# Will this change to a Trainium2 kernel pass its check?

The kernel runs 3 model parts in a row (switch, bloom560, glmedge) on the 8 cores of one Trainium2 chip. It is written with Tile and Bass and kept as a source tree under src/, which a build step joins into one file. The check builds it, runs it in the instruction-level simulator with the race detector on, and compares the outputs with a reference. The source before the change passes.

## The change

~~~diff
--- a/src/bloom/inputs.py
+++ b/src/bloom/inputs.py
@@ -3,11 +3,10 @@
 from src.common.linear import accumulate, evacuate
 from src.common.stream import Load, matrix
 BL_LOADS = [
-    Load("bl_wo", "sw.proj", matrix("bloom560_w_o"), 4, (0, 4)),
-    Load("bl_wo", "experts", matrix("bloom560_w_o"), 4, (4, 8)),
+    Load("bl_wo", "experts", matrix("bloom560_w_o"), 4),
     Load("bl_up", "experts", matrix("bloom560_w_up"), 2),
     Load("bl_down", "bl.qkv", matrix("bloom560_w_down"), 4, (0, 12)),
-    Load("bl_down", "bl.hot", matrix("bloom560_w_down"), 4, (12, 16)),
+    Load("bl_down", "bl.proj", matrix("bloom560_w_down"), 4, (12, 16)),
 ]
 def clear_folded(env, b):
     for key, slot in (("tail", "bl_tail"), ("ga", "bl_ga"), ("ba", "bl_ba")):
--- a/src/bloom/mlp.py
+++ b/src/bloom/mlp.py
@@ -64,7 +64,7 @@
 def odd_half(env, b, n):
     part = slice(n * 512, (n + 1) * 512)
     return b["link"].to_all(env.g["all"][:, part], b["y1"][0:HALF, part], [0, 1])
-def even_tokens(env, b):
+def even_tokens(env, b, home):
     for f in range(AHEAD, KF):
         up(env, b, f, of_both(b, False), lambda h: h[:, 2:4, :][:, ::-1, :])
         if f == AHEAD:
@@ -73,6 +73,7 @@
                 fold(env, i, "act")
     env.nc.scalar.preload_act_table_set(EXP_LN)
     b["link"].run(odd_half(env, b, 1))
+    b["link"].run(home())
     return sums(env, b, False, 0)
 def last_sums(env, b):
     sums(env, b, False, 1)()
--- a/src/bloom/output.py
+++ b/src/bloom/output.py
@@ -2,6 +2,10 @@
 from src.common.exchange import root_stores
 from src.common.kinds import P
 from src.common.order import by_place
+def clear(env, b, g):
+    g["y"] = env.sb("gl_y")
+    env.nc.gpsimd.memset(g["y"][:], 0.0)
+    env.nc.gpsimd.memset(b["every"][HALF:P, :, 512:1024], 0.0)
 def parts(env, b):
     (odd, _), (even, _) = by_place(env.outs[1], "i r d")
     return {"odd": (b["every"][0:HALF, :, :], b["y1"][0:HALF, :], odd)} | {
--- a/src/bloom/plan.py
+++ b/src/bloom/plan.py
@@ -38,6 +38,6 @@
     Slot("bl_theirs", (D,), "bl.hot", "gl.out"),
     Slot("bl_from", (D,), "bl.proj", "gl.out"),
     Slot("bl_y1", (D,), "bl.hot", "gl.out"),
-    Slot("bl_y1_every", (8, D), "bl.proj", "gl.out"),
+    Slot("bl_every", (8, D), "sw.combine", "gl.out"),
 ]
 
--- a/src/bloom/project.py
+++ b/src/bloom/project.py
@@ -4,8 +4,8 @@
 from src.common.kinds import ACT, ALU
 from src.common.linear import accumulate, halves, keep_warm
 def open_link(env, b, g):
-    b["pair"], b["from"], b["every"] = env.sb("bl_pair"), env.sb("bl_from"), env.sb("bl_y1_every")
-    env.nc.gpsimd.memset(b["every"][64:128, :, 512:1024], 0.0)
+    b["pair"], b["from"] = env.sb("bl_pair"), env.sb("bl_from")
+    g["all"], g["parts"] = env.sb("gl_all"), env.sb("gl_parts")
     b["link"] = Link(env, [b["pair"][:, 1].rearrange("p k t -> p (k t)"), b["from"][:], g["all"][:], g["parts"][:, :, :],
                            b["every"][:, :, :], g["y"][:, :, :]], 12, tied=False)
 def project_out(env, b):
--- a/src/bloom/qkv.py
+++ b/src/bloom/qkv.py
@@ -1,11 +1,12 @@
-from src.bloom.config import KQ
+from src.bloom.config import KQ, NEW
 from src.common.exchange import Link
 from src.common.kinds import F32, P
 from src.common.linear import evacuate, two_turns
 PARTS = ((0, 1), (1, 3), (3, 6))
 def open_share(env, t, b):
-    b["hall"], t["every"] = [env.sb(f"bl_hall{part}") for part in range(len(PARTS))], env.sb("sw_y0_every")
-    b["share"] = Link(env, [*(tile[:].rearrange("p r k t -> p r (k t)") for tile in b["hall"]), t["every"][:, :, :]],
+    b["hall"], b["every"] = [env.sb(f"bl_hall{part}") for part in range(len(PARTS))], env.sb("bl_every")
+    t["every"] = b["every"][:, :, 0:NEW]
+    b["share"] = Link(env, [*(tile[:].rearrange("p r k t -> p r (k t)") for tile in b["hall"]), t["every"]],
                       len(PARTS) + 1, stream="bloom")
 def share(env, t, b):
     link = b["share"]
@@ -13,7 +14,7 @@
                                 b["ht"][:, first:last, :].rearrange("p k t -> p (k t)"), "repeat", "R p x -> S p R x")
                  for tile, (first, last) in zip(b["hall"], PARTS)]:
         mark()
-    link.run(link.to_root(t["every"][:, :, :], t["y0"][:]))
+    link.run(link.to_root(t["every"], t["y0"][:]))
     link.close()
 class Projections:
     def __init__(self, env, b):
--- a/src/common/attention.py
+++ b/src/common/attention.py
@@ -87,7 +87,7 @@
         if step.finish:
             step.finish(self.bank)
             self.bank = None
-    def run(self, extra):
+    def run(self, extra, late=()):
         n, self.bank = len(self.units), None
         self.scores(0)
         for i in range(n + 5):
@@ -97,6 +97,8 @@
                 self.softmax(i)
             if i < len(extra):
                 extra[i]()
+            if n <= i < n + len(late):
+                late[i - n]()
             if n <= i < n + 3:
                 self.idle(2 if i == n else 1)
             if 3 <= i < n + 3:
--- a/src/common/exchange.py
+++ b/src/common/exchange.py
@@ -1,6 +1,7 @@
 from concourse.bass import Dst, RemoteDMATransfer, Src
 from src.common.kinds import GROUPS
 from src.common.routes import CROSSING, ENGINE_PAIRS, FAN_ENGINES, arms, engines_between, peer_of, rank_of, reach
+RING = 13
 class Link:
     def __init__(self, env, buffers, count=1, stream=None, tied=True):
         self.env = env
@@ -9,7 +10,6 @@
         self.cc = self.guard.__enter__()
         self.sems = list(self.cc.sems)
     def close(self):
-        assert not self.sems
         self.guard.__exit__(None, None, None)
     def take(self, count=1):
         taken, self.sems = self.sems[:count], self.sems[count:]
--- a/src/glm/inputs.py
+++ b/src/glm/inputs.py
@@ -1,9 +1,9 @@
 from src.common.stream import Load, matrix
 GL_LOADS = [
     Load("gl_gate", "bl.qkv", matrix("glmedge_w_gate"), 4),
-    Load("gl_up", "bl.proj", matrix("glmedge_w_up"), 4, (0, 12)),
+    Load("gl_up", "bl.proj", matrix("glmedge_w_up"), 4, (0, 8)),
+    Load("gl_up", "bl.hot", matrix("glmedge_w_up"), 4, (8, 16)),
     Load("gl_down", "bl.hot", matrix("glmedge_w_down"), 2, (0, 4)),
     Load("gl_down", "gl.hidden", matrix("glmedge_w_down"), 2, (4, 6)),
 ]
-GL_FIRST = [Load("gl_up", "bl.hot", matrix("glmedge_w_up"), 4, (12, 16))]
 
--- a/src/glm/output.py
+++ b/src/glm/output.py
@@ -2,9 +2,6 @@
 from src.common.kinds import ALU, F32, P
 from src.common.linear import accumulate
 from src.glm.config import OUT
-def clear(env, g):
-    g["all"], g["parts"], g["y"] = (env.sb(f"gl_{n}") for n in ("all", "parts", "y"))
-    env.nc.gpsimd.memset(g["y"][:], 0.0)
 def spread(env, b, g):
     return b["link"].broadcast(g["parts"][:], g["part"][:], "rearrange", "R p (S n) -> S p R n")
 def total(env, g):
--- a/src/glm/plan.py
+++ b/src/glm/plan.py
@@ -16,6 +16,6 @@
     Slot("gl_part", (D,), "gl.down", "gl.out"),
     Slot("gl_parts", (8, OUT), "bl.proj", "gl.out"),
     Slot("gl_sum", (OUT,), "gl.out", "gl.out"),
-    Slot("gl_y", (8, OUT), "bl.proj", "gl.out"),
+    Slot("gl_y", (8, OUT), "bl.attn", "gl.out"),
 ]
 
--- a/src/schedule.py
+++ b/src/schedule.py
@@ -28,7 +28,7 @@
          "bl.cold", "gl.hidden", "gl.down", "bl.last", "gl.out"]
 def run(tc, ins, outs):
     slots = COMMON_SLOTS + SW_SLOTS + BL_SLOTS + GL_SLOTS + attention_slots("sw") + attention_slots("bl")
-    env = Env(tc, ins, outs, slots, ORDER, sw_inputs.SW_LOADS + gl_inputs.GL_FIRST + bl_inputs.BL_LOADS + gl_inputs.GL_LOADS)
+    env = Env(tc, ins, outs, slots, ORDER, sw_inputs.SW_LOADS + bl_inputs.BL_LOADS + gl_inputs.GL_LOADS)
     with tc.manual_schedule():
         switch(env)
         bloom(env)
@@ -57,25 +57,23 @@
     bl_inputs.alibi(env, b)
     env.enter("sw.attn")
     t["v"] = env.sb("sw_v")
-    sw_attend.attend(env, t, sw_qkv.values(env, t))
+    sw_attend.attend(env, t, sw_qkv.values(env, t), sw_route.busiest(env, t))
     sw_attend.swap(env, t)
     env.enter("sw.proj")
+    sw_route.load_most(env, t)
     env.vec.turn(LATE, late, "v_late")
-    keep_warm(env, 3, "wide")
-    sw_route.busiest(env, t)
     sw_route.setup(env, t)
     keep_warm(env, 5)
     sw_project.project_out(env, t)
+    sw_combine.more_rounds(env, t)
     first = sw_experts.one_round(env, t, meanwhile=lambda: while_tokens_travel(env))
     env.enter("sw.combine")
-    sw_combine.more_rounds(env, t)
     bl_qkv.open_share(env, t, b)
-    keep_warm(env, 13, "wide")
+    keep_warm(env, 9, "wide")
     sw_combine.output(env, t, first, bl_norm.watch_first(env, t))
 def while_tokens_travel(env):
-    sw_route.turn_pickers(env, env.t)
     bl_inputs.load_rows(env, env.b)
-    keep_warm(env, 10)
+    keep_warm(env, 5)
     bl_inputs.fold(env, env.b)
 def bloom(env):
     t, b = env.t, env.b
@@ -90,23 +88,23 @@
     env.enter("bl.attn")
     bl_attend.open_swap(env, b)
     sw_combine.store(env, t)
+    bl_output.clear(env, b, env.g)
     bl_attend.attend(env, b, rest_of_v)
     bl_attend.swap(env, b)
+    env.enter("bl.proj")
+    bl_project.open_link(env, b, env.g)
     keep_warm(env, 12)
-    env.enter("bl.proj")
-    gl_output.clear(env, env.g)
-    bl_project.open_link(env, b, env.g)
     bl_project.project_out(env, b)
     env.enter("bl.hot")
     bl_mlp.odd_tokens(env, b)
     env.enter("bl.cold")
-    b["use"] = bl_mlp.even_tokens(env, b)
+    b["use"] = bl_mlp.even_tokens(env, b, lambda: bl_output.home(env, b, "odd"))
 def glm(env):
     b, g = env.b, env.g
     env.enter("gl.hidden")
     gl_prep.turn(env, g)
     b["use"]()
-    b["link"].run(bl_mlp.swap(b, False, 0), bl_output.home(env, b, "odd"))
+    b["link"].run(bl_mlp.swap(b, False, 0))
     gl_prep.scales(env, g)
     bl_output.store(env, b, "odd")
     gl_hidden.hidden(env, g)
--- a/src/switch/attend.py
+++ b/src/switch/attend.py
@@ -1,12 +1,12 @@
 import concourse.bass as bass
 from src.common.attention import Pipeline, Step, Unit
-from src.common.exchange import Link
+from src.common.exchange import RING, Link
 from src.common.kinds import P
 def prepare(env, t):
     t["mix_t"], t["mix_in"] = env.sb("sw_mix_t"), env.sb("sw_mix_in")
-    t["swap"] = Link(env, [t["mix_in"][:]])
+    t["swap"] = Link(env, [t["mix_in"][:]], RING)
     env.nc.gpsimd.memset(t["mix_t"][64:128, :, :], 0.0)
-def attend(env, t, extra):
+def attend(env, t, extra, late):
     nc = env.nc
     mix_t = t["mix_t"]
     def flip(i):
@@ -28,7 +28,7 @@
                     bias[:, first - P * i:first - P * i + 1024], 1024, head)
     steps = [Step([unit(i, head) for head in range(2 if i < 4 else 1)], flip(i), finish(i) if i % 4 == 3 else None)
              for i in range(8)]
-    Pipeline(env, "sw", steps).run(extra)
+    Pipeline(env, "sw", steps).run(extra, late)
 def swap(env, t):
     t["swap"].broadcast(t["mix_in"][:], t["mix_t"][:], "rearrange", "R p S t -> S p R t")()
     t["swap"].close()
--- a/src/switch/combine.py
+++ b/src/switch/combine.py
@@ -2,15 +2,16 @@
 from src.common.order import by_place
 from src.switch.config import ROUNDS, SLOTS
 from src.switch.experts import gather, one_round
-from src.switch.route import next_round
+from src.switch.route import to_round
 def more_rounds(env, t):
     with env.tc.If(t["most_here"] > SLOTS):
         for _ in range(ROUNDS - 1):
-            next_round(env, t)
+            to_round(env, t, 1)
             gather(env, t, t["x2"], *one_round(env, t))
+        to_round(env, t, 1 - ROUNDS)
 def output(env, t, first, then):
     t["y0"] = env.sb("sw_y0")
     gather(env, t, t["y0"], *first, then)
 def store(env, t):
-    root_stores(env, [(out, t["every"][part, :, :]) for out, part in by_place(env.outs[0], "i r d")])
+    root_stores(env, [(out, t["every"][part, :, :]) for out, part in by_place(env.outs[0], "r i d")])
 
--- a/src/switch/experts.py
+++ b/src/switch/experts.py
@@ -3,6 +3,7 @@
 from src.common.linear import accumulate, evacuate, halves
 from src.common.pipe import Job, Pipe
 from src.switch.config import D, EXPERTS, KD, KF, SLOTS, STACK
+from src.switch.route import turn_pickers
 COLS = EXPERTS * SLOTS
 HALF = SLOTS // STACK
 def dispatch(env, t):
@@ -70,6 +71,7 @@
     t["back"] = [env.sb(f"sw_back{j}") for j in range(STACK)]
     t["home"] = [env.sb(f"sw_home{j}" if meanwhile else f"sw_home_more{j}") for j in range(STACK)]
     dispatch(env, t)
+    turn_pickers(env, t)
     if meanwhile:
         env.w.open("experts", env.arrived(t["in"]))
         meanwhile()
--- a/src/switch/inputs.py
+++ b/src/switch/inputs.py
@@ -6,7 +6,7 @@
     Load("sw_gate", "start", matrix("switch_w_gate", 0), 2),
     Load("sw_up", "start", matrix("switch_w_up", 0), 2),
     Load("sw_down", "start", matrix("switch_w_down", 0), 3, (0, 6)),
-    Load("sw_down", "experts", matrix("switch_w_down", 0), 3, (6, 12)),
+    Load("sw_down", "sw.proj", matrix("switch_w_down", 0), 3, (6, 12)),
 ]
 def load_tokens(env, t):
     nc = env.nc
--- a/src/switch/plan.py
+++ b/src/switch/plan.py
@@ -30,17 +30,16 @@
     Slot("sw_h2", (D,), "sw.proj", "sw.combine"),
     Slot("sw_gates", (8, EXPERTS), "sw.norm", "sw.combine"),
     Slot("sw_gown", (EXPERTS,), "sw.norm", "sw.combine"),
-    Slot("sw_each", (EXPERTS,), "sw.proj", "sw.combine"),
-    Slot("sw_by_core", (16,), "sw.proj", "sw.combine"),
-    Slot("sw_mask", (8, EXPERTS), "sw.proj", "sw.combine"),
+    Slot("sw_each", (EXPERTS,), "sw.attn", "sw.combine"),
+    Slot("sw_by_core", (16,), "sw.attn", "sw.combine"),
+    Slot("sw_mask", (8, EXPERTS), "sw.attn", "sw.combine"),
     Slot("sw_mown", (EXPERTS,), "sw.proj", "sw.combine"),
-    Slot("sw_most", (2,), "sw.proj", "sw.combine", "f32"),
-    Slot("sw_rounds", (1,), "sw.proj", "sw.combine", "i32"),
+    Slot("sw_most", (2,), "sw.attn", "sw.combine", "f32"),
+    Slot("sw_rounds", (1,), "sw.attn", "sw.combine", "i32"),
     Slot("sw_pos", (EXPERTS,), "sw.proj", "sw.combine", "f32"),
     Slot("sw_pick", (SLOT_COLS,), "sw.proj", "sw.combine"),
     Slot("sw_gpick", (STACK, 128), "sw.proj", "sw.combine"),
     Slot("sw_gpick_t", (STACK, 128), "sw.proj", "sw.combine"),
-    Slot("sw_gpick_t_more", (STACK, 128), "sw.combine", "sw.combine"),
     Slot("sw_out", (8, KD * SLOTS), "sw.proj", "sw.combine"),
     Slot("sw_in", (8, KD * SLOTS), "sw.proj", "sw.combine"),
     Slot("sw_gate", (KD, F), "sw.norm", "sw.combine"),
@@ -50,8 +49,7 @@
     Slot("sw_act", (SLOT_COLS,), "sw.proj", "sw.combine", "f32", bufs=4),
     *(Slot(f"sw_back{j}", (D,), "sw.proj", "sw.combine") for j in range(STACK)),
     *(Slot(f"sw_home{j}", (D,), "sw.proj", "sw.combine") for j in range(STACK)),
-    *(Slot(f"sw_home_more{j}", (D,), "sw.combine", "sw.combine") for j in range(STACK)),
+    *(Slot(f"sw_home_more{j}", (D,), "sw.proj", "sw.proj") for j in range(STACK)),
     Slot("sw_y0", (D,), "sw.combine", "bl.attn"),
-    Slot("sw_y0_every", (8, D), "sw.combine", "bl.attn"),
 ]
 
--- a/src/switch/route.py
+++ b/src/switch/route.py
@@ -1,26 +1,27 @@
 from src.common.kinds import ALU, AX, BF16, F32, P, bcast
-from src.common.linear import keep_warm
 from src.switch.config import EXPERTS, SLOTS, STACK
 FAR = 4096.0
 def busiest(env, t):
     nc = env.nc
-    t["mask"], each, t["most"] = env.sb("sw_mask"), env.sb("sw_each"), env.sb("sw_most")
-    nc.vector.tensor_scalar(out=t["mask"][:], in0=t["gates"][:], scalar1=0.0, scalar2=None, op0=ALU.not_equal)
-    with nc.allow_low_precision("counts up to 8"):
-        nc.vector.reduce_sum(out=each[:], in_=t["mask"][:].rearrange("p n e -> p e n"), axis=AX.X)
-    ps = env.ps("low", [P, EXPERTS], F32)
-    nc.tensor.matmul(ps[:], lhsT=env.consts.block[:], rhs=each[:], start=True, stop=True)
-    keep_warm(env, 4, "wide")
-    nc.vector.reduce_max(out=t["most"][:, 0:1], in_=ps[:], axis=AX.X)
-    flat = env.sb("sw_by_core")
-    nc.vector.tensor_copy(out=flat[:, 0:1], in_=t["most"][:, 0:1])
-    row = env.ps("low", [P, P], F32)
-    nc.tensor.matmul(row[0:1, :], lhsT=flat[:, 0:1], rhs=env.consts.ident[:], start=True, stop=True)
-    keep_warm(env, 2, "wide")
-    nc.vector.reduce_max(out=t["most"][0:1, 1:2], in_=row[0:1, :], axis=AX.X)
-    t["rounds"] = env.sb("sw_rounds")
-    nc.vector.tensor_copy(out=t["rounds"][0:1, :], in_=t["most"][0:1, 1:2])
-    t["most_here"] = nc.values_load(t["rounds"][0:1, 0:1], min_val=0, max_val=P)
+    t["mask"], t["each"], t["most"], t["flat"], t["rounds"] = (
+        env.sb("sw_" + n) for n in ("mask", "each", "most", "by_core", "rounds"))
+    def mask():
+        nc.vector.tensor_scalar(out=t["mask"][:], in0=t["gates"][:], scalar1=0.0, scalar2=None, op0=ALU.not_equal)
+        with nc.allow_low_precision("counts up to 8"):
+            nc.vector.reduce_sum(out=t["each"][:], in_=t["mask"][:].rearrange("p n e -> p e n"), axis=AX.X)
+    def by_core():
+        ps = env.ps("mid", [P, EXPERTS], F32)
+        nc.tensor.matmul(ps[:], lhsT=env.consts.block[:], rhs=t["each"][:], start=True, stop=True)
+        nc.vector.reduce_max(out=t["most"][:, 0:1], in_=ps[:], axis=AX.X)
+        nc.vector.tensor_copy(out=t["flat"][:, 0:1], in_=t["most"][:, 0:1])
+    def most():
+        row = env.ps("mid", [P, P], F32)
+        nc.tensor.matmul(row[0:1, :], lhsT=t["flat"][:, 0:1], rhs=env.consts.ident[:], start=True, stop=True)
+        nc.vector.reduce_max(out=t["most"][0:1, 1:2], in_=row[0:1, :], axis=AX.X)
+        nc.vector.tensor_copy(out=t["rounds"][0:1, :], in_=t["most"][0:1, 1:2])
+    return [mask, by_core, most]
+def load_most(env, t):
+    t["most_here"] = env.nc.values_load(t["rounds"][0:1, 0:1], min_val=0, max_val=P)
 def places(env, t):
     nc = env.nc
     t["mown"], t["pos"] = env.sb("sw_mown"), env.sb("sw_pos")
@@ -39,8 +40,8 @@
         out=gpick[:].rearrange("p j (e c) -> p e j c", e=EXPERTS),
         in0=pick[:].rearrange("p (e j c) -> p e j c", e=EXPERTS, j=STACK),
         in1=t["gown"][:].unsqueeze(2).unsqueeze(3).broadcast_to([P, EXPERTS, STACK, SLOTS // STACK]), op=ALU.mult)
-def turn_pickers(env, t, more=""):
-    t["gpick_t"] = env.sb("sw_gpick_t" + more)
+def turn_pickers(env, t):
+    t["gpick_t"] = env.sb("sw_gpick_t")
     flipped = env.ps("low", [P, STACK, P], BF16)
     for j in range(STACK):
         env.nc.tensor.transpose(flipped[:, j, :], t["gpick"][:, j, :], env.consts.ident[:])
@@ -50,8 +51,7 @@
     for n in ("pick", "gpick"):
         t[n] = env.sb("sw_" + n)
     pickers(env, t)
-def next_round(env, t):
-    env.nc.vector.tensor_scalar(out=t["pos"][:], in0=t["pos"][:], scalar1=-float(SLOTS), scalar2=None, op0=ALU.add)
+def to_round(env, t, step):
+    env.nc.vector.tensor_scalar(out=t["pos"][:], in0=t["pos"][:], scalar1=-float(SLOTS) * step, scalar2=None, op0=ALU.add)
     pickers(env, t)
-    turn_pickers(env, t, "_more")
 
~~~

## Review

The change moves slots, loads, the routing counts, the shared every tile and the home transfer of the odd half. The diff alone does not show how stages follow each other. The question for src/schedule.py is in which order env.enter, the loads, the links and the three models stand before the change.

~~~text
$ cat -n src/schedule.py | sed -n '1,80p'
1	from src.bloom import attend as bl_attend
2	from src.bloom import inputs as bl_inputs
3	from src.bloom import mlp as bl_mlp
4	from src.bloom import norm as bl_norm
5	from src.bloom import output as bl_output
6	from src.bloom import project as bl_project
7	from src.bloom import qkv as bl_qkv
8	from src.bloom.plan import BL_SLOTS
9	from src.common.env import Env
10	from src.common.linear import keep_warm
11	from src.common.plan import COMMON_SLOTS, attention_slots
12	from src.common.vectors import LATE
13	from src.glm import down as gl_down
14	from src.glm import hidden as gl_hidden
15	from src.glm import inputs as gl_inputs
16	from src.glm import output as gl_output
17	from src.glm import prep as gl_prep
18	from src.glm.plan import GL_SLOTS
19	from src.switch import attend as sw_attend
20	from src.switch import combine as sw_combine
21	from src.switch import experts as sw_experts
22	from src.switch import inputs as sw_inputs
23	from src.switch import project as sw_project
24	from src.switch import qkv as sw_qkv
25	from src.switch import route as sw_route
26	from src.switch.plan import SW_SLOTS
27	ORDER = ["sw.norm", "sw.qkv", "sw.attn", "sw.proj", "sw.combine", "bl.norm", "bl.qkv", "bl.attn", "bl.proj", "bl.hot",
28	         "bl.cold", "gl.hidden", "gl.down", "bl.last", "gl.out"]
29	def run(tc, ins, outs):
30	    slots = COMMON_SLOTS + SW_SLOTS + BL_SLOTS + GL_SLOTS + attention_slots("sw") + attention_slots("bl")
31	    env = Env(tc, ins, outs, slots, ORDER, sw_inputs.SW_LOADS + gl_inputs.GL_FIRST + bl_inputs.BL_LOADS + gl_inputs.GL_LOADS)
32	    with tc.manual_schedule():
33	        switch(env)
34	        bloom(env)
35	        glm(env)
36	    env.close()
37	def switch(env):
38	    t, b = env.t, env.b
39	    env.enter("sw.norm")
40	    sw_inputs.load_tokens(env, t)
41	    sw_inputs.load_attention(env, t)
42	    env.find_core()
43	    env.consts.first()
44	    sw_inputs.load_tables(env, t)
45	    sw_inputs.load_own(env, t)
46	    late = env.vec.load(LATE, "v_late_rows")
47	    env.w.open("start")
48	    sw_qkv.norm(env, t)
49	    sw_qkv.gained_weights(env, t)
50	    env.consts.rest()
51	    sw_attend.prepare(env, t)
52	    bl_inputs.clear_folded(env, b)
53	    bl_inputs.load_folded(env, b)
54	    env.enter("sw.qkv")
55	    sw_qkv.project(env, t)
56	    env.consts.orders()
57	    bl_inputs.alibi(env, b)
58	    env.enter("sw.attn")
59	    t["v"] = env.sb("sw_v")
60	    sw_attend.attend(env, t, sw_qkv.values(env, t))
61	    sw_attend.swap(env, t)
62	    env.enter("sw.proj")
63	    env.vec.turn(LATE, late, "v_late")
64	    keep_warm(env, 3, "wide")
65	    sw_route.busiest(env, t)
66	    sw_route.setup(env, t)
67	    keep_warm(env, 5)
68	    sw_project.project_out(env, t)
69	    first = sw_experts.one_round(env, t, meanwhile=lambda: while_tokens_travel(env))
70	    env.enter("sw.combine")
71	    sw_combine.more_rounds(env, t)
72	    bl_qkv.open_share(env, t, b)
73	    keep_warm(env, 13, "wide")
74	    sw_combine.output(env, t, first, bl_norm.watch_first(env, t))
75	def while_tokens_travel(env):
76	    sw_route.turn_pickers(env, env.t)
77	    bl_inputs.load_rows(env, env.b)
78	    keep_warm(env, 10)
79	    bl_inputs.fold(env, env.b)
80	def bloom(env):
~~~

schedule.py shows ORDER and the switch stage. The remaining question is how bloom and glm order the links, the stores and the clear before the change.

~~~text
$ cat -n src/schedule.py | sed -n '80,122p'
80	def bloom(env):
81	    t, b = env.t, env.b
82	    env.enter("bl.norm")
83	    bl_norm.first_norm(env, t, b)
84	    bl_qkv.share(env, t, b)
85	    bl_inputs.spread_rows(env, b)
86	    keep_warm(env, 18)
87	    env.enter("bl.qkv")
88	    rest_of_v = bl_qkv.project(env, b)
89	    bl_norm.residual(env, t, b)
90	    env.enter("bl.attn")
91	    bl_attend.open_swap(env, b)
92	    sw_combine.store(env, t)
93	    bl_attend.attend(env, b, rest_of_v)
94	    bl_attend.swap(env, b)
95	    keep_warm(env, 12)
96	    env.enter("bl.proj")
97	    gl_output.clear(env, env.g)
98	    bl_project.open_link(env, b, env.g)
99	    bl_project.project_out(env, b)
100	    env.enter("bl.hot")
101	    bl_mlp.odd_tokens(env, b)
102	    env.enter("bl.cold")
103	    b["use"] = bl_mlp.even_tokens(env, b)
104	def glm(env):
105	    b, g = env.b, env.g
106	    env.enter("gl.hidden")
107	    gl_prep.turn(env, g)
108	    b["use"]()
109	    b["link"].run(bl_mlp.swap(b, False, 0), bl_output.home(env, b, "odd"))
110	    gl_prep.scales(env, g)
111	    bl_output.store(env, b, "odd")
112	    gl_hidden.hidden(env, g)
113	    bl_output.even_half(env, b)
114	    env.enter("gl.down")
115	    gl_down.down(env, g)
116	    shares_there = gl_output.spread(env, b, g)
117	    env.enter("bl.last")
118	    bl_mlp.last_sums(env, b)
119	    shares_there()
120	    env.enter("gl.out")
121	    gl_output.total(env, g)
122	    bl_output.last(env, b, g)
~~~

The change removes an assertion in Link.close and takes 13 semaphores for one swap. The question for src/common/exchange.py is how semaphores are taken, waited for and released.

~~~text
$ cat -n src/common/exchange.py | sed -n '1,64p'
1	from concourse.bass import Dst, RemoteDMATransfer, Src
2	from src.common.kinds import GROUPS
3	from src.common.routes import CROSSING, ENGINE_PAIRS, FAN_ENGINES, arms, engines_between, peer_of, rank_of, reach
4	class Link:
5	    def __init__(self, env, buffers, count=1, stream=None, tied=True):
6	        self.env = env
7	        self.guard = env.tc.collective(replica_groups=GROUPS, shared_outs=buffers, sems=count, stream=stream,
8	                                       alternate_barrier_sems=not tied)
9	        self.cc = self.guard.__enter__()
10	        self.sems = list(self.cc.sems)
11	    def close(self):
12	        assert not self.sems
13	        self.guard.__exit__(None, None, None)
14	    def take(self, count=1):
15	        taken, self.sems = self.sems[:count], self.sems[count:]
16	        assert len(taken) == count, "open the link with more semaphores"
17	        return taken
18	    def broadcast(self, dst, src, kind, pattern):
19	        (sem,) = self.take()
20	        count = self.cc.remote_dma_broadcast_einops(dst, src, remote_sem=sem, **{kind: pattern})
21	        return lambda: self.cc.wait_inc(sem, count, acquire=[dst])
22	    def run(self, *steps):
23	        for arm in arms(self.env):
24	            for send, _ in steps:
25	                send(arm)
26	        for _, mark in steps:
27	            mark()
28	    def to_peer(self, dst, src):
29	        (sem,) = self.take()
30	        def send(arm):
31	            peer, mask = peer_of(arm)
32	            self.cc.remote_dma(dst, src, remote_sem=sem, pid=peer.pnc, routing_id=peer.rid, dma_engine_mask=mask)
33	        return send, lambda: self.cc.wait_inc(sem, 16, acquire=[dst])
34	    def to_all(self, dst, src, senders):
35	        (sem,) = self.take()
36	        rows = src.shape[0]
37	        def send(arm):
38	            if rank_of(arm) in senders:
39	                first = senders.index(rank_of(arm)) * rows
40	                self.cc.remote_dma_fused(fan_out(arm, sem, dst[first:first + rows], src))
41	        return send, lambda: self.cc.wait_inc(sem, len(senders) * FAN_ENGINES, acquire=[dst])
42	    def to_root(self, every, mine):
43	        (sem,) = self.take()
44	        def send(arm):
45	            root, mask = reach(arm, 0)
46	            self.cc.remote_dma(every[:, rank_of(arm), :], mine, remote_sem=sem, pid=root.pnc, routing_id=root.rid,
47	                               dma_engine_mask=mask)
48	            if not rank_of(arm):
49	                self.cc.wait_inc(sem, sum(engines_between(r, 0) for r in range(8)), acquire=[every])
50	        return send, lambda: None
51	def root_stores(env, stores):
52	    for arm in arms(env):
53	        if not rank_of(arm):
54	            for out, src in stores:
55	                env.nc.gpsimd.dma_start(out=out, in_=src)
56	def fan_out(arm, recv, slot, src):
57	    near, far = ([pair for pair in ENGINE_PAIRS if bool(pair & CROSSING) == crosses] for crosses in (False, True))
58	    sends = []
59	    for to in range(8):
60	        core, _ = reach(arm, to)
61	        mask = (near if to // 4 == rank_of(arm) // 4 else far).pop()
62	        sends.append(RemoteDMATransfer(srcs=[Src(src)], dma_engine_mask=mask,
63	                                       dsts=[Dst(slot, rid=core.rid, pnc=core.pnc, write_sem=recv.sem)]))
64	    return sends
~~~

Link line 12 asserts that no semaphore is left. The hazards are overlap in bl_every, gpick_t after the rounds, the 13 swap semaphores and byte fit. The question is what gather reads.

~~~text
$ cat -n src/switch/experts.py | sed -n '1,78p'
1	from src.common.exchange import Link
2	from src.common.kinds import ACT, ALU, F32, P
3	from src.common.linear import accumulate, evacuate, halves
4	from src.common.pipe import Job, Pipe
5	from src.switch.config import D, EXPERTS, KD, KF, SLOTS, STACK
6	COLS = EXPERTS * SLOTS
7	HALF = SLOTS // STACK
8	def dispatch(env, t):
9	    out = t["out"][:].rearrange("p e (k s) -> p k e s", k=KD)
10	    for k in range(0, KD, 2):
11	        ps = env.ps("low" if k == 2 else "mid", [P, 2, COLS], F32)
12	        for i in range(2):
13	            accumulate(env, ps[:, i, :], [(t["h2"][:, (k + i) * P:(k + i + 1) * P], t["pick"][:])])
14	        evacuate(env, out[:, k:k + 2, :, :], ps[:].rearrange("p k (e s) -> p k e s", e=EXPERTS), "act" if k == 2 else "dve")
15	    link = Link(env, [t["in"][:]])
16	    link.broadcast(t["in"][:], t["out"][:], "rearrange", "R p S x -> S p R x")()
17	    link.close()
18	RING = ["mid", "low", "mid", "low"]
19	def hidden_jobs(env, t, acts):
20	    nc = env.nc
21	    inp = t["in"][:].rearrange("p r (k s) -> p k r s", k=KD)
22	    def job(f):
23	        def product(bank):
24	            for i, w in enumerate((env.w["sw_gate"], env.w["sw_up"])):
25	                _, last = accumulate(env, bank[:, i * COLS:(i + 1) * COLS].rearrange("p (r s) -> p r s", r=8), (
26	                    (w[:, k, f * P:(f + 1) * P], inp[:, k, :, :]) for k in range(KD)))
27	            return last
28	        def relu(bank, i):
29	            return nc.scalar.activation(out=acts[i % len(RING)][:], in_=bank[:, 0:COLS], func=ACT.Relu)
30	        def times(bank, i):
31	            g, u = (x.rearrange("p (r j c) -> p r j c", r=8, j=STACK)
32	                    for x in (acts[i % len(RING)][:], bank[:, COLS:2 * COLS]))
33	            out = t["hid"][:, f, :].rearrange("p (j r c) -> p r j c", j=STACK, r=8)
34	            return nc.vector.tensor_tensor(out=out, in0=g, in1=u, op=ALU.mult)
35	        return Job(product, [("act", relu), ("dve", times)])
36	    return [job(f) for f in range(KF)]
37	def result_jobs(env, t, pipe):
38	    def job(j, n):
39	        part = slice(n * 384, (n + 1) * 384)
40	        def product(bank):
41	            pairs = [(t["hid"][:, f, j * P:(j + 1) * P], env.w["sw_down"][:, f, part]) for f in range(KF)]
42	            if j == n == 0:
43	                return pipe.sum_behind(bank[:, 0:384], pairs, "dve", 1, 0)
44	            return accumulate(env, bank[:, 0:384], pairs)[1]
45	        on = "act" if n else "dve"
46	        return Job(product, [(on, lambda bank, i: evacuate(env, t["back"][j][:, part], bank[:, 0:384], on))],
47	                   finishes=(t["back"][j],))
48	    return [job(j, n) for j in range(STACK) for n in range(2)]
49	def mlp(env, t):
50	    acts = [env.sb("sw_act") for _ in RING]
51	    tiles = [t["hid"], t["in"], *t["back"], *acts, *(env.w["sw_" + n] for n in ("gate", "up", "down"))]
52	    pipe = Pipe(env, "experts", RING, tiles)
53	    pipe.run(hidden_jobs(env, t, acts) + result_jobs(env, t, pipe))
54	    link = Link(env, [home[:] for home in t["home"]], STACK)
55	    for mark in [link.broadcast(home[:], back[:], "rearrange", "R (S c) d -> S (R c) d")
56	                 for home, back in zip(t["home"], t["back"])]:
57	        mark()
58	    link.close()
59	def gather(env, t, out, home, gpick_t, then=lambda n: None):
60	    def product(ps, n):
61	        accumulate(env, ps[:], ((gpick_t[:, j, :], home[j][:, n * 384:(n + 1) * 384]) for j in range(STACK)))
62	    def add(ps, n):
63	        part = slice(n * 384, (n + 1) * 384)
64	        env.nc.vector.tensor_tensor(out=out[:, part], in0=ps[:], in1=t["x2"][:, part], op=ALU.add)
65	        then(n)
66	    halves(env, D, product, add)
67	def one_round(env, t, meanwhile=None):
68	    for n in ("out", "in", "hid"):
69	        t[n] = env.sb("sw_" + n)
70	    t["back"] = [env.sb(f"sw_back{j}") for j in range(STACK)]
71	    t["home"] = [env.sb(f"sw_home{j}" if meanwhile else f"sw_home_more{j}") for j in range(STACK)]
72	    dispatch(env, t)
73	    if meanwhile:
74	        env.w.open("experts", env.arrived(t["in"]))
75	        meanwhile()
76	    mlp(env, t)
77	    assert HALF == 16
78	    return t["home"], t["gpick_t"]
~~~

gather line 59 takes the tile that one_round line 78 returned. The routing counts move into the attention tail. The question for src/common/attention.py is which PSUM banks and engines the steps of Pipeline use.

~~~text
$ cat -n src/common/attention.py | sed -n '1,80p'
1	from dataclasses import dataclass
2	from typing import Any, Callable
3	from src.common.kinds import ACT, ALU, BF16, F32, P, bcast
4	HEAD = 64
5	@dataclass
6	class Unit:
7	    q: Any
8	    k: Callable
9	    v: Callable
10	    bias: Any
11	    width: int
12	    place: int = 0
13	class Step:
14	    def __init__(self, units, flip: Callable, finish: Callable = None):
15	        self.units, self.flip, self.finish = units, flip, finish
16	        self.out = self.total = None
17	class Pipeline:
18	    def __init__(self, env, layer, steps):
19	        self.env, self.nc, self.layer, self.steps = env, env.nc, layer, steps
20	        self.units = [(step, unit) for step in steps for unit in step.units]
21	        self.s_ps, self.p, self.t_ps, self.pt = {}, {}, {}, {}
22	    def sb(self, name):
23	        return self.env.sb(f"{self.layer}_at_{name}")
24	    def scores(self, i):
25	        unit = self.units[i][1]
26	        ps = self.s_ps[i] = self.env.ps("wide", [P, 1024], F32)
27	        self.nc.tensor.matmul(ps[:, 0:512], lhsT=self.env.consts.ident[:], rhs=self.env.consts.warm[:], start=True,
28	                              stop=True)
29	        for n in range(0, unit.width, 512):
30	            w = min(512, unit.width - n)
31	            mm = self.nc.tensor.matmul(ps[:, n:n + w], lhsT=unit.q, rhs=unit.k(n // 512, w), start=True, stop=True)
32	            if i == n == 0:
33	                self.env.w.open(f"{self.layer}.attn", mm)
34	    def idle(self, turns):
35	        ps = self.env.ps("wide", [P, 1024], F32)
36	        for _ in range(turns):
37	            self.nc.tensor.matmul(ps[:, 0:512], lhsT=self.env.consts.ident[:], rhs=self.env.consts.warm[:], start=True,
38	                                  stop=True)
39	    def softmax(self, i):
40	        step, unit = self.units[i]
41	        w, s, top = unit.width, self.sb("s"), self.sb("top")
42	        self.nc.vector.tensor_tensor_reduce(out=s[:, :w], in0=self.s_ps.pop(i)[:, :w], in1=unit.bias, scale=-1.0,
43	                                            scalar=3.0e38, op0=ALU.add, op1=ALU.min, accum_out=top[:])
44	        if step.total is None:
45	            step.total = self.sb("sum")
46	        p = self.p[i] = self.sb("p")
47	        self.nc.scalar.activation(out=p[:, :w], in_=s[:, :w], func=ACT.Exp, bias=top[:], scale=-1.0,
48	                                  accum_out=step.total[:, unit.place:unit.place + 1])
49	    def flip(self, i):
50	        p = self.p.pop(i)
51	        ps = self.t_ps[i] = self.env.ps("mid", [P, 8, P], BF16)
52	        for j in range(self.units[i][1].width // P):
53	            self.nc.tensor.transpose(ps[:, j, :], p[:, j * P:(j + 1) * P], self.env.consts.ident[:])
54	    def cut(self, i):
55	        tiles = self.units[i][1].width // P
56	        return tiles if tiles < 4 else (tiles + 1) // 2
57	    def copy(self, i, on):
58	        tiles, cut = self.units[i][1].width // P, self.cut(i)
59	        if on == "act":
60	            self.pt[i] = self.sb("pt")
61	            if cut < tiles:
62	                self.nc.scalar.copy(out=self.pt[i][:, cut:tiles, :], in_=self.t_ps[i][:, cut:tiles, :])
63	        else:
64	            self.nc.vector.tensor_copy(out=self.pt[i][:, :cut, :], in_=self.t_ps.pop(i)[:, :cut, :])
65	    def values(self, i):
66	        step, unit = self.units[i]
67	        if step.out is None:
68	            step.out = self.env.ps("low", [P, len(step.units), HEAD], F32)
69	        pt, tiles = self.pt.pop(i), unit.width // P
70	        for j in range(tiles):
71	            self.nc.tensor.matmul(step.out[:, unit.place, :], lhsT=pt[:, j, :], rhs=unit.v(j), start=j == 0,
72	                                  stop=j == tiles - 1)
73	    def last_of_step(self, i):
74	        return 0 <= i < len(self.units) and self.units[i][0].units[-1] is self.units[i][1]
75	    def scale(self, i):
76	        step, n = self.units[i][0], len(self.units[i][0].units)
77	        inv = self.sb("inv")
78	        self.nc.vector.reciprocal(out=inv[:, :n], in_=step.total[:, :n])
79	        step.mix = self.sb("mix")
80	        self.nc.vector.tensor_tensor(out=step.mix[:, :n * HEAD].rearrange("p (n c) -> p n c", n=n), in0=step.out[:],
~~~

Store patterns depend on by_place. The question is what the definition of by_place does with its pattern.

~~~text
$ grep -rnE 'def |rearrange|w\.open|return|assert' src/common/order.py
4:def by_place(out, dims):
5:    by_parity = out[:, :].rearrange(f"(r i two) d -> two {dims}", r=8, two=2)
6:    return [(by_parity[parity], part) for parity, part in PLACES]
7:def after(env, late, early, sync=True, why="order by hand"):
~~~

Line 5 of order.py reshapes to the letters in dims, and by_place yields a view per parity with a part from PLACES. The question is what PLACES holds, which values D, SLOTS and ROUNDS have, and where root_stores stands.

~~~text
$ grep -rnE 'PLACES|^(D|HALF|SLOTS|ROUNDS|STACK|EXPERTS|KD|KF|F|NEW|OUT)\b|root_stores|ROUNDS|, SLOTS' src
src/bloom/config.py:1:D = 1024
src/bloom/config.py:2:KD = D // 128
src/bloom/config.py:3:NEW = 768
src/bloom/config.py:6:F = 4096
src/bloom/config.py:8:KF = FH // 128
src/bloom/output.py:2:from src.common.exchange import root_stores
src/bloom/output.py:15:    root_stores(env, [(out, every)])
src/bloom/mlp.py:8:HALF = P // 2
src/switch/experts.py:5:from src.switch.config import D, EXPERTS, KD, KF, SLOTS, STACK
src/switch/experts.py:7:HALF = SLOTS // STACK
src/switch/config.py:2:D = 768
src/switch/config.py:3:KD = D // 128
src/switch/config.py:5:F = 1536
src/switch/config.py:6:KF = F // 128
src/switch/config.py:7:EXPERTS = 8
src/switch/config.py:9:SLOTS = 32
src/switch/config.py:10:ROUNDS = 4
src/switch/config.py:11:STACK = 2
src/switch/inputs.py:2:from src.common.order import PLACES
src/switch/inputs.py:34:        for parity, part in PLACES:
src/switch/route.py:3:from src.switch.config import EXPERTS, SLOTS, STACK
src/switch/route.py:36:    count = env.consts.count[:, 0:SLOTS].unsqueeze(1).broadcast_to([P, EXPERTS, SLOTS])
src/switch/route.py:37:    nc.vector.tensor_tensor(out=view, in0=count, in1=bcast(t["pos"][:], SLOTS), op=ALU.is_equal)
src/switch/route.py:41:        in1=t["gown"][:].unsqueeze(2).unsqueeze(3).broadcast_to([P, EXPERTS, STACK, SLOTS // STACK]), op=ALU.mult)
src/switch/project.py:5:HALF = D // 2
src/switch/plan.py:2:from src.switch.config import BIAS_A, BIAS_B, D, EXPERTS, F, KD, KF, SLOTS, STACK
src/switch/combine.py:1:from src.common.exchange import root_stores
src/switch/combine.py:3:from src.switch.config import ROUNDS, SLOTS
src/switch/combine.py:8:        for _ in range(ROUNDS - 1):
src/switch/combine.py:15:    root_stores(env, [(out, t["every"][part, :, :]) for out, part in by_place(env.outs[0], "i r d")])
src/common/order.py:3:PLACES = ((1, slice(0, P // 2)), (0, slice(P // 2, P)))
src/common/order.py:6:    return [(by_parity[parity], part) for parity, part in PLACES]
src/common/exchange.py:51:def root_stores(env, stores):
src/glm/config.py:1:D = 2048
src/glm/config.py:3:KD = D // 128
src/glm/config.py:5:F = 6144
src/glm/config.py:7:KF = FC // 128
src/glm/config.py:8:OUT = D // 8
src/glm/hidden.py:5:HALF = FC // 2
~~~

PLACES splits P into two halves of 64 rows, so the change from i r d to r i d makes the output view 8 by 64 against a source of 64 by 8. route.py lines 36 to 37 compare a count with pos; the change restores pos with a step of 1-ROUNDS. The question is what busiest, places and pickers do with pos, and which PSUM banks they take.

~~~text
$ cat -n src/switch/route.py | sed -n '1,56p'
1	from src.common.kinds import ALU, AX, BF16, F32, P, bcast
2	from src.common.linear import keep_warm
3	from src.switch.config import EXPERTS, SLOTS, STACK
4	FAR = 4096.0
5	def busiest(env, t):
6	    nc = env.nc
7	    t["mask"], each, t["most"] = env.sb("sw_mask"), env.sb("sw_each"), env.sb("sw_most")
8	    nc.vector.tensor_scalar(out=t["mask"][:], in0=t["gates"][:], scalar1=0.0, scalar2=None, op0=ALU.not_equal)
9	    with nc.allow_low_precision("counts up to 8"):
10	        nc.vector.reduce_sum(out=each[:], in_=t["mask"][:].rearrange("p n e -> p e n"), axis=AX.X)
11	    ps = env.ps("low", [P, EXPERTS], F32)
12	    nc.tensor.matmul(ps[:], lhsT=env.consts.block[:], rhs=each[:], start=True, stop=True)
13	    keep_warm(env, 4, "wide")
14	    nc.vector.reduce_max(out=t["most"][:, 0:1], in_=ps[:], axis=AX.X)
15	    flat = env.sb("sw_by_core")
16	    nc.vector.tensor_copy(out=flat[:, 0:1], in_=t["most"][:, 0:1])
17	    row = env.ps("low", [P, P], F32)
18	    nc.tensor.matmul(row[0:1, :], lhsT=flat[:, 0:1], rhs=env.consts.ident[:], start=True, stop=True)
19	    keep_warm(env, 2, "wide")
20	    nc.vector.reduce_max(out=t["most"][0:1, 1:2], in_=row[0:1, :], axis=AX.X)
21	    t["rounds"] = env.sb("sw_rounds")
22	    nc.vector.tensor_copy(out=t["rounds"][0:1, :], in_=t["most"][0:1, 1:2])
23	    t["most_here"] = nc.values_load(t["rounds"][0:1, 0:1], min_val=0, max_val=P)
24	def places(env, t):
25	    nc = env.nc
26	    t["mown"], t["pos"] = env.sb("sw_mown"), env.sb("sw_pos")
27	    nc.vector.tensor_scalar(out=t["mown"][:], in0=t["gown"][:], scalar1=0.0, scalar2=None, op0=ALU.not_equal)
28	    ps = env.ps("low", [P, EXPERTS], F32)
29	    nc.tensor.matmul(ps[:], lhsT=env.consts.before[:], rhs=t["mown"][:], start=True, stop=True)
30	    nc.vector.tensor_scalar(out=t["pos"][:], in0=t["mown"][:], scalar1=-FAR, scalar2=FAR, op0=ALU.mult, op1=ALU.add)
31	    nc.vector.tensor_tensor(out=t["pos"][:], in0=t["pos"][:], in1=ps[:], op=ALU.add)
32	def pickers(env, t):
33	    nc = env.nc
34	    pick, gpick = t["pick"], t["gpick"]
35	    view = pick[:].rearrange("p (e s) -> p e s", e=EXPERTS)
36	    count = env.consts.count[:, 0:SLOTS].unsqueeze(1).broadcast_to([P, EXPERTS, SLOTS])
37	    nc.vector.tensor_tensor(out=view, in0=count, in1=bcast(t["pos"][:], SLOTS), op=ALU.is_equal)
38	    nc.vector.tensor_tensor(
39	        out=gpick[:].rearrange("p j (e c) -> p e j c", e=EXPERTS),
40	        in0=pick[:].rearrange("p (e j c) -> p e j c", e=EXPERTS, j=STACK),
41	        in1=t["gown"][:].unsqueeze(2).unsqueeze(3).broadcast_to([P, EXPERTS, STACK, SLOTS // STACK]), op=ALU.mult)
42	def turn_pickers(env, t, more=""):
43	    t["gpick_t"] = env.sb("sw_gpick_t" + more)
44	    flipped = env.ps("low", [P, STACK, P], BF16)
45	    for j in range(STACK):
46	        env.nc.tensor.transpose(flipped[:, j, :], t["gpick"][:, j, :], env.consts.ident[:])
47	    env.nc.vector.tensor_copy(out=t["gpick_t"][:], in_=flipped[:])
48	def setup(env, t):
49	    places(env, t)
50	    for n in ("pick", "gpick"):
51	        t[n] = env.sb("sw_" + n)
52	    pickers(env, t)
53	def next_round(env, t):
54	    env.nc.vector.tensor_scalar(out=t["pos"][:], in0=t["pos"][:], scalar1=-float(SLOTS), scalar2=None, op0=ALU.add)
55	    pickers(env, t)
56	    turn_pickers(env, t, "_more")
~~~

route.py line 54 moves pos by SLOTS, so steps of 1, 1, 1 and -3 restore it. The listing of attention.py ended at line 80, before Pipeline.run, and two of the late steps, by_core and most, take mid banks while the tail runs. The question for the rest of src/common/attention.py is whether the loop still flips into mid once i reaches n.

~~~text
$ cat -n src/common/attention.py | sed -n '80,115p'
80	        self.nc.vector.tensor_tensor(out=step.mix[:, :n * HEAD].rearrange("p (n c) -> p n c", n=n), in0=step.out[:],
81	                                     in1=bcast(inv[:, :n], HEAD), op=ALU.mult)
82	    def end(self, i):
83	        step = self.units[i][0]
84	        if self.bank is None:
85	            self.bank = self.env.ps("low", [P, 4, P], F32)
86	        step.flip(self.bank, step.mix)
87	        if step.finish:
88	            step.finish(self.bank)
89	            self.bank = None
90	    def run(self, extra):
91	        n, self.bank = len(self.units), None
92	        self.scores(0)
93	        for i in range(n + 5):
94	            if i + 1 < n:
95	                self.scores(i + 1)
96	            if i < n:
97	                self.softmax(i)
98	            if i < len(extra):
99	                extra[i]()
100	            if n <= i < n + 3:
101	                self.idle(2 if i == n else 1)
102	            if 3 <= i < n + 3:
103	                self.values(i - 3)
104	            if 1 <= i <= n:
105	                self.flip(i - 1)
106	            if self.last_of_step(i - 3):
107	                self.scale(i - 3)
108	            if 1 <= i <= n:
109	                self.copy(i - 1, "act")
110	            if 2 <= i <= n:
111	                self.copy(i - 2, "dve")
112	            if i == n:
113	                self.copy(n - 1, "dve")
114	            if self.last_of_step(i - 4):
115	                self.end(i - 4)
~~~

Attention lines 104 to 105 stop the flips at i equal to n. No line read says whether dma_start refuses unequal shapes. The question is how the run ends on the swapped store axes.

## Verdict

1. The change puts the switch output and the bloom output in one tile, bl_every, moves routing counts into the attention tail and extra rounds ahead of the first, sends the odd half home earlier, and turns the switch store's pattern from "i r d" to "r i d".
2. Extra rounds: pos moves by SLOTS three times and back by three (ROUNDS is 4), so the first round sees its old pickers; gpick_t is turned again after dispatch. This point is closed in value.
3. Late counts: by_core starts at i = n+1, the last flip runs at i = n (attention.py lines 104 to 105). No flip into mid follows; the wait on the mid buffers was not read in the scheduler.
4. Shared tile: the store traces before clear, and open_link lists bl_every in shared_outs. The two are likely ordered.
5. Swap: removing assert not self.sems lets a link close with 12 untaken slots of the 13 in RING. This point is open. The byte fit of the new lifetimes was not computed. This point is open too.
6. Store, the heaviest: order.py line 5 gives an output view of 8 by 64 by 768 under "r i d", while every[part] stays 64 by 8 by 768, because to_root writes every[:, rank, :]. The counts are equal, so the DMA likely pairs elements in flat order, and source (p, r) lands at flat row 8p + r instead of row 64r + p. Tokens are likely permuted. A refusal for shape remains possible; no line read excludes it. Result: wrong values.

Forecast: wrong values.

## The check

~~~text
tile_stack_switch_bloom560_glmedge.py: 43 modules, 1692 lines
Relative error of output 0 in the simulator: 1.401e+00
Relative error of output 1 in the simulator: 6.661e-03
Relative error of output 2 in the simulator: 7.617e-03
E   AssertionError: relative error 1.401375e+00 > 2e-2 in output 0
E   assert 1.4013745833730689 < 0.02
1 failed
~~~

## Finding the cause

The check built and ran the kernel; output 0 failed at 1.401 against 0.02, while outputs 1 and 2 were reported at 6.661e-03 and 7.617e-03. The question is whether restoring the axis order of the switch store alone brings output 0 inside the limit.

The message names output 0 with relative error 1.401375; outputs 1 and 2 stay below 0.02. In src/switch/combine.py, store pairs t["every"][part, :, :] with by_place(env.outs[0], "r i d"). order.py line 5 makes that view 8 by 64 by 768, while the tile part is 64 by 8 by 768, rows first, because to_root writes every[:, rank, :] for each rank. The build accepted the unlike shapes, so the DMA likely pairs elements in flat order: row p of rank r lands at flat place 8p + r instead of 64r + p within its parity. The changed letters in store set it off; the old line had "i r d", as parts in src/bloom/output.py still has.

~~~diff
--- a/src/switch/combine.py
+++ b/src/switch/combine.py
@@ -13,5 +13,5 @@
     t["y0"] = env.sb("sw_y0")
     gather(env, t, t["y0"], *first, then)
 def store(env, t):
-    root_stores(env, [(out, t["every"][part, :, :]) for out, part in by_place(env.outs[0], "r i d")])
+    root_stores(env, [(out, t["every"][part, :, :]) for out, part in by_place(env.outs[0], "i r d")])
 
~~~

The kernel likely builds and runs as before, the error of output 0 falls to the order of 1e-2 or less, outputs 1 and 2 keep 6.661e-03 and 7.617e-03, and the check passes, unless a second fault hides behind the permutation.

~~~text
tile_stack_switch_bloom560_glmedge.py: 43 modules, 1692 lines
Relative error of output 0 in the simulator: 3.939e-03
Relative error of output 1 in the simulator: 6.661e-03
Relative error of output 2 in the simulator: 7.617e-03
1 passed
~~~

## Why

In src/switch/combine.py, the changed store passed "r i d" to by_place, so line 5 of src/common/order.py laid out each parity's output view as 8 by 64 by 768, while the source, t["every"][part, :, :], stayed 64 by 8 by 768. The build accepted the pair, and output 0 alone went over the limit of 0.02, with a relative error of 1.401. Restoring "i r d" in that one line, with the rest of the change kept, brought output 0 to 3.939e-03 and left the printed errors of outputs 1 and 2 unchanged. The runs isolate that line as the cause; how the failing store paired rows and ranks was not printed. In these runs the switch store failed with the view's first two axes swapped against its source, and held with both in the same order, rows before ranks.

Read before the verdict: src/schedule.py:1-80, src/schedule.py:80-122, src/common/exchange.py:1-64, src/switch/experts.py:1-78, src/common/attention.py:1-80, src/switch/route.py:1-56, src/common/attention.py:80-115.
